# Will this change to a Trainium2 kernel pass its check?

The kernel runs 3 model parts in a row (gpt2xl, stablelm, starcoder3) on the 8 cores of one Trainium2 chip. It is written with Tile and Bass and kept as a source tree under src/, which a build step joins into one file. The check builds it, runs it in the instruction-level simulator with the race detector on, and compares the outputs with a reference. The source before the change passes.

## The change

~~~diff
--- a/src/common/exchange.py
+++ b/src/common/exchange.py
@@ -26,7 +26,7 @@
                               dma_engine_mask=peer.peer_dma_mask)
             else:
                 cc.wait_entry_barrier(synchronizes=[out])
-                cc.wait_inc(sem, sum(p.peer_dma_mask.bit_count() for p in peers), acquire=[out])
+                cc.wait_inc(sem, sum(p.peer_dma_mask.bit_count() for p in peers), acquire=[out[1:8]])
         m.nc.sync.dma_start(out[0], src)
 def opened(m, outs, sems):
     return m.tc.collective(replica_groups=CHIP, sems=sems, shared_outs=outs)
--- a/src/gpt2xl/exchanges.py
+++ b/src/gpt2xl/exchanges.py
@@ -5,7 +5,7 @@
         hi = lo + 16 * (blocks[1] - blocks[0])
         x.scatter(m.mixown[lo:hi, :, :], m.mix[half][:, blocks[0]:blocks[1], :], "R (S a) i f -> S (i a) R f")
 def gather_h2(m, x):
-    for dst, src in zip(m.h2T, (m.h2own[:, 0, 0:c.CUT], m.h2own[:, 0, c.CUT:], m.h2own[:, 1])):
+    for dst, src in zip(m.h2T, (m.h2own[:, 1, 0:c.CUT], m.h2own[:, 1, c.CUT:], m.h2own[:, 0])):
         x.gather(dst.rearrange("p r k t -> p r (k t)"), src.rearrange("p k t -> p (k t)"), "R p f -> S p R f")
 def scatter_part(m, x, b):
     x.scatter(m.recv[b], m.part[b % 2], "R (S a) n -> S (R a) n")
--- a/src/gpt2xl/plan.py
+++ b/src/gpt2xl/plan.py
@@ -3,9 +3,9 @@
 def place(m):
     p = m.arena.place
     m.hT = [p(f"hT{h}", "D", h * 9984, [128, c.KT, c.HALF]) for h in range(2)]
-    tiles = ((0, c.CUT), (5376, c.KT - c.CUT), (9984, c.KT))
+    tiles = ((9984, c.CUT), (15360, c.KT - c.CUT), (0, c.KT))
     m.h2T = [p(f"h2T{i}", "D", at, [128, 8, n, 48]) for i, (at, n) in enumerate(tiles)]
-    m.recv = [p(f"recv{b}", "D", b * 3200, [128, c.D]) for b in range(c.BLOCKS)]
+    m.recv = [p(f"recv{b}", "D", at, [128, c.D]) for b, at in enumerate((9984, 13184, 0, 3200, 6400, 9600))]
     m.wqk = [p(f"wqk{i}", "E", 3328 * i, [128, c.KT, 128]) for i in range(3)]
     m.wv = p("wv", "E", 9984, [128, c.KT, 192])
     m.w24 = p("w24", "E", 14976, [128, c.KT, 192])
--- a/src/gpt2xl/up.py
+++ b/src/gpt2xl/up.py
@@ -2,7 +2,7 @@
 from src.gpt2xl import config as c
 ACT = mybir.ActivationFunctionType
 def tokens(m, half, k):
-    if half:
+    if not half:
         return m.h2T[2][:, :, k, :]
     return m.h2T[0][:, :, k, :] if k < c.CUT else m.h2T[1][:, :, k - c.CUT, :]
 def leave(m, s, half, f, bank, read):
@@ -13,12 +13,12 @@
     mark = m.act.tick(m.nc.scalar.activation(dst, src, ACT.Gelu_apprx_tanh, bias=m.cols1[:, 56 + f:57 + f]))
     bank.freed = (mark,)
     s.last(m.act, bank.f32, hid, m.cols1)
-def run(m, s, half, banks, after_first=None):
-    for group in ((0, 1, 2, 3), (4, 5, 6)) if not half else [(f,) for f in range(c.FT)]:
+def run(m, s, half, banks, groups, after_first=None):
+    for group in groups:
         marks = {}
         for ks in (range(c.CUT), range(c.CUT, c.KT)):
             for f in group:
-                bank = banks[(c.FT * half + f) % len(banks)]
+                bank = banks[f % len(banks)]
                 w = m.wup[:, :, 128 * f:128 * f + 128] if f < 6 else m.wup6
                 if not ks[0]:
                     m.pe.wait(*bank.freed)
@@ -26,10 +26,10 @@
                     inst = m.nc.tensor.matmul(bank.f32[:, 0:c.HALF], w[:, k, :], tokens(m, half, k), start=k == 0, stop=k == c.KT - 1)
                 marks[f] = m.pe.tick(inst)
                 s.last(m.pe, bank.f32, m.wup if f < 6 else m.wup6)
-            s.last(m.pe, *(m.h2T[2:] if half else m.h2T[0:1 + (ks[0] > 0)]))
+            s.last(m.pe, *(m.h2T[0:1 + (ks[0] > 0)] if half else m.h2T[2:]))
             if after_first and ks[0]:
                 after_first(marks[group[0]])
                 after_first = None
         for f in group:
-            leave(m, s, half, f, banks[(c.FT * half + f) % len(banks)], marks[f])
+            leave(m, s, half, f, banks[f % len(banks)], marks[f])
 
--- a/src/schedule.py
+++ b/src/schedule.py
@@ -59,11 +59,9 @@
     def loads_of_the_next(mark):
         weights(m, s, [(m.wd2, "stablelm_w_down")], mark)
         hidden2.up_weights(m, s)
-        keys3.load(m, s, m.V3, "v_past")
-    with section(m, "up0") as s:
-        up.run(m, s, 0, m.bank[0:4], loads_of_the_next)
+        down2.load_selectors(m, s)
     with section(m, "up1") as s:
-        up.run(m, s, 1, m.bank[0:4])
+        up.run(m, s, 1, m.bank[0:4], ((0, 1, 2, 3), (4, 5, 6)), loads_of_the_next)
 def block(m, x, b, banks, before=None):
     with section(m, f"down{b}") as s:
         if before:
@@ -72,81 +70,88 @@
     exchanges.scatter_part(m, x, b)
 def gpt2xl_down(m, x):
     low, high = m.bank[0:4], m.bank[4:8]
-    block(m, x, 0, high, lambda s: project3.load(m, s))
-    block(m, x, 1, low, lambda s: down2.load_selectors(m, s))
-    block(m, x, 2, high)
-    centred = {}
-    def sums(s):
+    block(m, x, 0, high)
+    block(m, x, 1, low)
+    with section(m, "up0") as s:
+        up.run(m, s, 0, high, [(f,) for f in range(4)])
         mark = finish.run(m, s, (0, 1), low, c2.STATS, enter2.statistics(m, s))
-        centred[0] = enter2.centre(m, s, mark)
-    block(m, x, 3, low, sums)
-    with section(m, "turn2") as s:
-        enter2.turn(m, s, centred[0], m.bank[0])
+        centred = enter2.centre(m, s, mark)
+        up.run(m, s, 0, high, [(f,) for f in range(4, 7)])
+        enter2.turn(m, s, centred, low[0])
     enter2.gather(m, x)
     exchanges.send_y0(m, x)
-    block(m, x, 4, high, lambda s: project3.key_value_weights(m, s))
-    block(m, x, 5, low)
 def ahead(m, x):
+    low, high = m.bank[0:4], m.bank[4:8]
+    block(m, x, 5, high)
+    block(m, x, 2, low, lambda s: project3.load(m, s))
     with section(m, "ahead") as s:
-        weights(m, s, [(m.wo3, "starcoder3_w_o")])
-        wide = lambda name: m.ins["starcoder3_" + name][None, :].partition_broadcast(24)
-        m.stream.load(s, m.b3w, [(m.b3w[:, a:a + n], wide(name)) for a, name, n in ((0, "b_q", 384), (384, "b_k", 32), (416, "b_v", 32))])
         ready = ahead2.hidden(m, s, m.bank[4:7])
-        ahead2.down(m, s, 0, (m.bank[7], m.bank[0]), ready)
+        first = ahead2.down(m, s, 0, (m.bank[7], m.bank[0]), ready)
+        second = ahead2.down(m, s, 1, m.bank[1:3], ready)
+        first(s)
     enter3.gather_parts(m, x, 0)
     with section(m, "ahead_b") as s:
-        ahead2.down(m, s, 1, m.bank[1:3], ready)
+        second(s)
     enter3.gather_parts(m, x, 1)
+    block(m, x, 3, high, lambda s: enter3.selectors(m, s))
+    block(m, x, 4, low)
     m.todo.add(hidden2.units(m, m.bank[5:8]) + down2.units(m, (m.bank[7], m.bank[5], m.bank[6])))
-    with section(m, "finish_b") as s:
-        m.todo.fill(s, 3)
-        finish.run(m, s, (2, 3, 4, 5), m.bank[0:4], c1.CHUNKS)
-        enter3.selectors(m, s)
-        m.todo.fill(s, 4)
 def starcoder3_enter(m, x):
-    down2.scatter_a(m, x)
-    exchanges.gather_rest(m, x)
     with section(m, "rows3") as s:
         mark = enter3.sums(m, s, m.bank[4])
-        enter3.own_columns(m, s, mark)
+        weights(m, s, [(m.wo3, "starcoder3_w_o")])
+        m.todo.fill(s)
+        mark = enter3.spread(m, s, mark, m.bank[0])
+        m.todo.fill(s)
+        mark = enter3.centre(m, s, mark, m.bank[0])
+        h3 = enter3.turn(m, s, mark, m.bank[1])
+        project3.run(m, s, h3, m.bank[2])
+def starcoder3_wait(m, x):
+    project3.scatter(m, x)
+    down2.scatter_a(m, x)
+    with section(m, "finish_b") as s:
+        m.todo.fill(s, 2)
+        finish.run(m, s, (2, 3, 4, 5), m.bank[0:4], c1.CHUNKS)
+        m.todo.fill(s, 3)
+    exchanges.gather_rest(m, x)
+    exchanges.store_y0(m)
+    with section(m, "own3") as s:
+        enter3.own_columns(m, s)
         m.stream.load(s, m.bo3w, [(m.bo3w, m.ins["starcoder3_b_o"][None, :].partition_broadcast(24))])
-        m.todo.fill(s)
-        mark = enter3.centre(m, s, enter3.spread(m, s, mark, m.bank[0]), m.bank[0])
-        m.todo.fill(s)
-        project3.run(m, s, enter3.turn(m, s, mark, m.bank[1]), m.bank[2])
-    project3.scatter(m, x)
-    exchanges.store_y0(m)
-    with section(m, "wait3") as s:
-        m.todo.fill(s, 6)
-        m.todo.flush(s)
-    assert not m.todo.units
-    for n in range(2):
-        down2.scatter_b(m, x, n)
+        m.todo.fill(s, 3)
 def starcoder3_attend(m, x):
     past, new = m.bank[1:3], m.bank[3]
     with section(m, "scores3") as s:
+        turned = rotary3.key(m, s)
+        views, marks = scores3.past_scores(m, s, rotary3.query(m, s, m.bank[0]), past)
+        m.todo.fill(s)
+        new_mark = scores3.new_scores(m, s, rotary3.key_columns(m, s, m.bank[4], turned), new)
+        m.todo.flush(s)
         m.act.tick(m.nc.scalar.activation(m.warm, m.minus_half, mybir.ActivationFunctionType.Exp))
         s.last(m.act, m.warm, m.minus_half)
-        turned = rotary3.key(m, s)
-        views, marks = scores3.past_scores(m, s, rotary3.query(m, s, m.bank[0]), past)
-        new_mark = scores3.new_scores(m, s, rotary3.key_columns(m, s, m.bank[4], turned), new)
-        m.sp.wait(new_mark)
+        keys3.load(m, s, m.V3, "v_past", new_mark)
     exchanges.store_rest(m)
     with section(m, "values3") as s:
         mark = scores3.minus_max(m, s, views, marks, new_mark, new, past, m.bank[0])
+        m.todo.fill(s)
         marks = scores3.exponentials(m, s, views, mark, new, past)
-        values3.run(m, s, marks, m.bank[4], m.bank[5])
+        m.todo.fill(s, 3)
+        values3.run(m, s, marks, m.bank[4], m.bank[0])
+        m.todo.flush(s)
     values3.gather(m, x)
-    with section(m, "finish2") as s:
-        down2.finish(m, s, m.bank[0])
+    for n in range(2):
+        down2.scatter_b(m, x, n)
+    with section(m, "warm3") as s:
         warm.keep(m, s, m.bank[7], 8)
-    down2.send(m, x)
 def starcoder3_leave(m, x):
     with section(m, "output3") as s:
         output3.run(m, s, m.bank[6])
     output3.gather(m, x)
+    with section(m, "finish2") as s:
+        down2.finish(m, s, m.bank[0])
+    down2.send(m, x)
+    output3.store(m)
     down2.store(m)
-    output3.store(m)
 def phase(m, sems, outs, *stages):
     with exchange.opened(m, outs, sems) as cc:
         x = exchange.Phase(m, cc)
@@ -163,6 +168,7 @@
     phase(m, 5, [m.mixown, m.K24, m.V24], gpt2xl_attention)
     phase(m, 3, m.h2T, gpt2xl_middle)
     gpt2xl_up(m)
-    phase(m, 13, [*m.recv, m.h1T, m.y0all, m.p16, m.p8], gpt2xl_down, ahead)
-    phase(m, 12, [m.recvA, m.recvB, m.q72, m.kn, m.vn, m.mixall, m.y0rest, m.y1a, m.y1b, m.y2], starcoder3_enter, starcoder3_attend, starcoder3_leave)
+    phase(m, 5, [*m.recv[0:2], m.h1T, m.y0all], gpt2xl_down)
+    phase(m, 8, [*m.recv[2:6], m.p16, m.p8], ahead, starcoder3_enter)
+    phase(m, 12, [m.recvA, m.recvB, m.q72, m.kn, m.vn, m.mixall, m.y0rest, m.y1a, m.y1b, m.y2], starcoder3_wait, starcoder3_attend, starcoder3_leave)
 
--- a/src/stablelm/ahead.py
+++ b/src/stablelm/ahead.py
@@ -34,6 +34,8 @@
     chains = [[(m.hidA[0:c.frows(f), f, :], m.wd2[0:c.frows(f), f, a:a + 512], 0) for f in range(c.FT)] + residual(m, slice(0, 64), a)
               for a in (1024 * n, 1024 * n + 512)]
     outs, mark = gemm.beside(m, s, c.NA, 512, banks, chains, ready[0], later={3: ready[1]})
-    for g, line in enumerate((m.dve, m.act)):
-        flip.copied(m, s, line, m.partA[n][:, 512 * g:512 * g + 512], outs[g], mark, banks[g])
+    def follow(s):
+        for g, line in enumerate((m.dve, m.act)):
+            flip.copied(m, s, line, m.partA[n][:, 512 * g:512 * g + 512], outs[g], mark, banks[g])
+    return follow
 
--- a/src/stablelm/enter.py
+++ b/src/stablelm/enter.py
@@ -24,10 +24,10 @@
     mark = m.pe.tick(inst)
     s.last(m.pe, m.xhatl, m.ident, bank.f32)
     gain, bias = (m.cols2[:, a:a + 16].unsqueeze(2).to_broadcast([128, 16, 16]) for a in (0, 16))
-    m.dve.wait(mark)
     for j in range(2):
         part = ps.rearrange("p (k j a) -> p j k a", k=16, j=2)[:, j]
-        tmp = m.gained[:, j, :].rearrange("p (k a) -> p k a", k=16)
+        tmp = m.gained.rearrange("p (k a) -> p k a", k=16)
+        m.dve.wait(mark)
         mark = m.dve.tick(nc.vector.tensor_tensor(tmp, part, gain, ALU.mult))
         m.dve.wait(mark)
         mark = m.dve.tick(nc.vector.tensor_tensor(m.h1own[j], tmp, bias, ALU.add))
--- a/src/stablelm/plan.py
+++ b/src/stablelm/plan.py
@@ -7,14 +7,14 @@
     m.wgu = p("wgu", "C", 40960, [128, c.KT, 128])
     m.wd2 = p("wd2", "A", 0, [128, c.FT, c.D])
     m.sel = p("sel", "G", 14976, [96, c.NA + c.NB])
-    m.xhatl = p("xhatl", "D", 2048, [96, c.D])
-    m.gained = p("gained", "D", 0, [128, 2, 256], F32)
+    m.xhatl = p("xhatl", "E", 8192, [96, c.D])
+    m.gained = p("gained", "E", 12288, [128, 256], F32)
     m.h1own = [p(f"h1own{j}", "G", 13952 + 512 * j, [128, c.KT, 16]) for j in range(2)]
-    m.h1T = p("h1T", "F", 11136, [128, 16, 256])
-    m.siluA = p("siluA", "F", 3072, [128, c.FT, c.NA], F32)
+    m.h1T = p("h1T", "E", 0, [128, 16, 256])
+    m.siluA = p("siluA", "F", 11136, [128, c.FT, c.NA], F32)
     m.hidA = p("hidA", "B", 41504, [128, c.FT, c.NA])
     m.partA = [p(f"partA{n}", "F", 2048 * n, [64, c.D // 2]) for n in range(2)]
-    m.recvA = p("recvA", "F", 4736, [64, c.D])
+    m.recvA = p("recvA", "F", 12672, [64, c.D])
     m.hid2 = p("hid2", "G", 0, [128, c.FT, c.NB])
     m.silu = [p(f"silu{i}", "G", 1536 + 512 * i, [128, c.NB], F32) for i in range(2)]
     m.part2 = [p(f"part2{n}", "B", 2048 * n, [128, 1024]) for n in range(2)]
--- a/src/starcoder3/enter.py
+++ b/src/starcoder3/enter.py
@@ -7,10 +7,10 @@
     x.gather(m.p16[:, 1024 * n:1024 * n + 1024], m.partA[n][1:33:2, :], "R p n -> S (R p) n")
     x.gather(m.p8[64 * n:64 * n + 64, :], m.partA[n][33:49:2, :], "R p n -> S (R p) n")
 def selectors(m, s):
-    src = m.ident.rearrange("p (g t) -> p g t", g=4).unsqueeze(2).to_broadcast([128, 4, 4, 32])
-    mark = m.dve.tick(m.nc.vector.tensor_copy(m.spread.rearrange("p g (h t) -> p g h t", h=4), src))
-    s.last(m.dve, m.spread, m.ident)
-    return mark
+    for n, to in enumerate(m.spread):
+        src = m.ident[:, 64 * n:64 * n + 64].rearrange("p (g t) -> p g t", g=2).unsqueeze(2).to_broadcast([128, 2, 4, 32])
+        m.dve.tick(m.nc.vector.tensor_copy(to.rearrange("p g (h t) -> p g h t", h=4), src))
+    s.last(m.dve, *m.spread, m.ident)
 def sums(m, s, bank):
     m.pe.wait(*bank.freed)
     for g in range(4):
@@ -37,9 +37,9 @@
     at = 0
     for g, n in enumerate((2, 2, 1, 1)):
         out, src = bank.f32[:, at:at + 6 * n].rearrange("p (i n) -> p i n", n=6), m.st3.unsqueeze(1).to_broadcast([128, n, 6])
-        inst, at = m.nc.tensor.matmul(out, m.spread[:, g, :], src, start=not g, stop=False, skip_group_check=True), at + 6 * n
+        inst, at = m.nc.tensor.matmul(out, m.spread[g // 2][:, g % 2, :], src, start=not g, stop=False, skip_group_check=True), at + 6 * n
     mark = m.pe.tick(inst)
-    s.last(m.pe, m.spread, m.st3, bank.f32)
+    s.last(m.pe, *m.spread, m.st3, bank.f32)
     return mark
 def centre(m, s, mark, bank):
     m.dve.wait(mark)
@@ -48,8 +48,8 @@
     s.last(m.dve, m.mv3, bank.f32)
     root, _ = norm.scales(m, s, m.mv3, c.EPS, mark, bias=False)
     return norm.centred(m, s, m.dve, m.xhat3, m.x3, m.mv3, root)
-def own_columns(m, s, ready):
-    whole = m.stream.load(s, m.x3w, [(m.x3w[:, 512 * g:512 * g + 512], m.x3[c.tokens(g % 4), :]) for g in range(6)], ready, reads=(m.x3,))
+def own_columns(m, s):
+    whole = m.stream.load(s, m.x3w, [(m.x3w[:, 512 * g:512 * g + 512], m.x3[c.tokens(g % 4), :]) for g in range(6)], reads=(m.x3,))
     m.stream.load(s, m.x3own, [(m.x3own, m.x3w[:, bass.ds(m.pid * 384, 384)])], whole, reads=(m.x3w,))
 def turn(m, s, ready, bank):
     nc = m.nc
--- a/src/starcoder3/plan.py
+++ b/src/starcoder3/plan.py
@@ -6,10 +6,10 @@
     m.Kn = p("Kn", "E", 0, [128, c.PAIRS, c.NJ, 128])
     m.V3 = p("V3", "E", 0, [128, c.PAIRS, c.NJ, 128])
     m.w3 = p("w3", "B", 0, [128, c.KT, 448])
-    m.w3s = p("w3s", "F", 0, [128, 2, c.KT, 32])
+    m.w3s = p("w3s", "E", 13312, [128, 2, c.KT, 32])
     m.b3w = p("b3w", "B", 42272, [24, 448])
-    m.p16 = p("p16", "D", 0, [128, c.DIN])
-    m.p8 = p("p8", "D", 4096, [128, c.DIN // 2])
+    m.p16 = p("p16", "D", 12800, [128, c.DIN])
+    m.p8 = p("p8", "D", 16896, [128, c.DIN // 2])
     m.wo3 = p("wo3", "B", 21504, [128, c.KT, 384])
     m.gb3 = p("gb3", "K", 1408, [128, 12, 4])
     m.stage3 = p("stage3", "H", 1024, [12, 512])
@@ -19,41 +19,41 @@
 def enter(m, p):
     m.x3w = m.nc.dram_tensor("x3w", [c.T, c.D], BF16)[:, :]
     m.arena.whole[m.x3w.tensor.name] = m.x3w
+    m.x3 = p("x3", "D", 12800, [128, 512])
+    m.xhat3 = p("xhat3", "D", 13824, [128, 512])
+    m.gained3 = p("gained3", "D", 14848, [128, c.KT, 24], F32)
+    m.h3T = p("h3T", "D", 17152, [128, c.KT, 24])
+    m.spread = [p("spread0", "G", 13952, [128, 2, 128], F32), p("spread1", "D", 18944, [128, 2, 128], F32)]
+    m.st3 = p("st3", "K", 1952, [128, 6], F32)
+    m.mv3 = p("mv3", "K", 2272, [128, 4], F32)
+    m.q3 = p("q3", "B", 0, [24, 448], F32)
+    m.q3low = p("q3low", "B", 1792, [24, 448], F32)
+def attention(m, p):
+    m.q72 = p("q72", "F", 16768, [72, 128], F32)
+    m.kn = p("kn", "F", 17280, [3, 256], F32)
+    m.vn = p("vn", "F", 18304, [3, 256], F32)
+    m.mixall = p("mixall", "B", 39936, [128, 8, 72])
+    m.y2 = p("y2", "E", 0, [24, 8, 384])
+    m.y3low = p("y3low", "H", 3712, [24, 384], F32)
     m.y3 = p("y3", "D", 0, [24, 384])
     m.x3own = p("x3own", "D", 1024, [24, 384])
-    m.gained3 = p("gained3", "D", 4096, [128, c.KT, 24], F32)
-    m.x3 = p("x3", "D", 16640, [128, 512])
-    m.xhat3 = p("xhat3", "D", 17664, [128, 512])
-    m.spread = p("spread", "D", 10496, [128, 4, 128], F32)
-    m.st3 = p("st3", "K", 1952, [128, 6], F32)
-    m.mv3 = p("mv3", "K", 2272, [128, 4], F32)
-    m.h3T = p("h3T", "B", 39936, [128, c.KT, 24])
-    m.q3 = p("q3", "D", 8192, [24, 448], F32)
-    m.q3low = p("q3low", "H", 3712, [24, 448], F32)
-def attention(m, p):
-    m.y2 = p("y2", "E", 0, [24, 8, 384])
-    m.y3low = p("y3low", "H", 3712, [24, 384], F32)
-    m.mixc = p("mixc", "D", 18432, [128, 24, 24])
-    m.q72 = p("q72", "H", 0, [72, 128], F32)
-    m.kn = p("kn", "H", 512, [3, 256], F32)
-    m.vn = p("vn", "H", 1536, [3, 256], F32)
-    m.mixall = p("mixall", "H", 2560, [128, 8, 72])
-    m.vnb = p("vnb", "D", 12544, [3, 256])
-    m.turn = [p(f"turn{i}", "D", 13056 + 512 * i, [72, 128], F32) for i in range(2)]
+    m.turn = [p(f"turn{i}", "D", 6912 + 512 * i, [72, 128], F32) for i in range(2)]
     m.turn += [p(f"turn{i}", "D", i * 1024, [3, 256], F32) for i in (2, 3)]
-    m.qr = p("qr", "D", 14080, [72, 128])
-    m.kr = p("kr", "D", 14336, [3, 256])
-    m.qT3 = p("qT3", "D", 14848, [128, 72])
-    m.kT3 = p("kT3", "D", 15008, [128, 2, 3])
-    m.mx3 = [p(f"mx3{i}", "D", 15040 + 160 * i, [128, 72]) for i in range(3)]
-    m.snb = p("snb", "D", 15520, [3, 72])
-    m.diag = p("diag", "D", 15680, [72, 72])
-    m.neg72 = p("neg72", "D", 15840, [72, 1], F32)
-    m.bo3w = p("bo3w", "D", 15872, [24, 384])
-    m.P3 = p("P3", "D", 6400, [128, c.NJ, c.NS])
-    m.pnew = p("pnew", "D", 8000, [3, 72])
-    m.mixT3 = p("mixT3", "D", 9984, [128, 72])
-    m.rs = p("rs", "D", 10144, [128, 72], F32)
+    m.P3 = p("P3", "D", 4096, [128, c.NJ, c.NS])
+    m.pnew = p("pnew", "D", 5696, [3, 72])
+    m.mixT3 = p("mixT3", "D", 5856, [128, 72])
+    m.rs = p("rs", "D", 6016, [128, 72], F32)
+    m.vnb = p("vnb", "D", 6400, [3, 256])
+    m.qr = p("qr", "D", 7936, [72, 128])
+    m.kr = p("kr", "D", 9984, [3, 256])
+    m.qT3 = p("qT3", "D", 10496, [128, 72])
+    m.kT3 = p("kT3", "D", 10656, [128, 2, 3])
+    m.mx3 = [p(f"mx3{i}", "D", 10688 + 160 * i, [128, 72]) for i in range(3)]
+    m.snb = p("snb", "D", 11168, [3, 72])
+    m.diag = p("diag", "D", 11328, [72, 72])
+    m.neg72 = p("neg72", "D", 11488, [72, 1], F32)
+    m.bo3w = p("bo3w", "D", 11520, [24, 384])
+    m.mixc = p("mixc", "D", 14848, [128, 24, 24])
     m.cosb = p("cosb", "K", 3040, [72, 64])
     m.sinb = p("sinb", "K", 3168, [72, 64])
     m.ss = p("ss", "K", 3296, [72, 2, 64], F32)
--- a/src/starcoder3/project.py
+++ b/src/starcoder3/project.py
@@ -2,11 +2,14 @@
 from src.starcoder3 import config as c
 def load(m, s):
     short = [m.ins["starcoder3_" + n].rearrange("(g p j) n -> p g (j n)", g=6, j=4) for n in ("w_k", "w_v")]
-    m.stream.load(s, m.w3s, [(m.w3s[:, i].rearrange("p (g j) n -> p g (j n)", j=4), w) for i, w in enumerate(short)])
+    ready = m.stream.load(s, m.w3s, [(m.w3s[:, i].rearrange("p (g j) n -> p g (j n)", j=4), w) for i, w in enumerate(short)])
     w_q = m.ins["starcoder3_w_q"].rearrange("(g p j) n -> p g j n", g=6, j=4)
     m.stream.load(s, m.w3, [(m.w3[:, 4 * g:4 * g + 4, 0:384], w_q[:, g]) for g in range(6)])
-def key_value_weights(m, s):
-    m.pool.settle()
+    wide = lambda name: m.ins["starcoder3_" + name][None, :].partition_broadcast(24)
+    m.stream.load(s, m.b3w, [(m.b3w[:, a:a + n], wide(name)) for a, name, n in ((0, "b_q", 384), (384, "b_k", 32), (416, "b_v", 32))])
+    key_value_weights(m, s, ready)
+def key_value_weights(m, s, ready):
+    m.pool.wait(ready)
     for i in range(2):
         m.pool.tick(m.nc.gpsimd.tensor_copy(m.w3[:, :, 384 + 32 * i:416 + 32 * i], m.w3s[:, i]))
     s.last(m.pool, m.w3, m.w3s)
~~~

## Review

The change moves tiles, splits a phase and narrows one acquire to out[1:8]. What does src/common/exchange.py show about who writes slot 0 of a gather?

~~~text
$ cat -n src/common/exchange.py | sed -n '1,60p'
1	from concourse import mybir
2	from concourse.replica_groups import get_cc_xor_peer_info
3	CHIP = [list(range(8))]
4	class Phase:
5	    def __init__(self, m, cc):
6	        self.m, self.cc, self.used = m, cc, 0
7	    def slot(self):
8	        self.used += 1
9	        return self.cc.sems[self.used - 1]
10	    def gather(self, out, src, pattern, **sizes):
11	        sem = self.slot()
12	        inc = self.cc.remote_dma_broadcast_einops(out, src, remote_sem=sem, repeat=pattern, sizes=sizes)
13	        self.cc.wait_inc(sem, inc, acquire=[out])
14	    def scatter(self, out, src, pattern, **sizes):
15	        sem = self.slot()
16	        inc = self.cc.remote_dma_broadcast_einops(out, src, remote_sem=sem, rearrange=pattern, sizes=sizes)
17	        self.cc.wait_inc(sem, inc, acquire=[out])
18	    def to_rank0(self, out, src):
19	        cc, sem, m = self.cc, self.slot(), self.m
20	        peers = [get_cc_xor_peer_info(rank, rank) for rank in range(1, 8)]
21	        for arm in m.tc.SwitchCoreId([mybir.EngineType.Pool], n=256):
22	            rank = arm.logical % 8
23	            if rank:
24	                peer = get_cc_xor_peer_info(arm.logical, rank, node_id_4=arm.node_id_4)
25	                cc.remote_dma(out[rank], src, remote_sem=sem, pid=peer.peer_pid, routing_id=peer.peer_routing_id,
26	                              dma_engine_mask=peer.peer_dma_mask)
27	            else:
28	                cc.wait_entry_barrier(synchronizes=[out])
29	                cc.wait_inc(sem, sum(p.peer_dma_mask.bit_count() for p in peers), acquire=[out])
30	        m.nc.sync.dma_start(out[0], src)
31	def opened(m, outs, sems):
32	    return m.tc.collective(replica_groups=CHIP, sems=sems, shared_outs=outs)
~~~

Lines 18-30 of src/common/exchange.py show that slots 1-7 come from remote_dma and slot 0 from a local nc.sync dma_start after the switch, so out[0] is not filled remotely. What do the top 80 lines of src/schedule.py show about the phases?

~~~text
$ cat -n src/schedule.py | sed -n '1,80p'
1	from concourse import mybir
2	from src.common import consts, exchange, warm
3	from src.common.lines import section
4	from src.common.stream import tiled
5	from src.gpt2xl import attention, down, exchanges, finish, front, head24, loads, norm2, pads, project, up, vectors
6	from src.gpt2xl import config as c1
7	from src.stablelm import ahead as ahead2
8	from src.stablelm import config as c2
9	from src.stablelm import down as down2
10	from src.stablelm import enter as enter2
11	from src.stablelm import hidden as hidden2
12	from src.starcoder3 import constants as constants3
13	from src.starcoder3 import enter as enter3
14	from src.starcoder3 import keys as keys3
15	from src.starcoder3 import output as output3
16	from src.starcoder3 import project as project3
17	from src.starcoder3 import rotary as rotary3
18	from src.starcoder3 import scores as scores3
19	from src.starcoder3 import values as values3
20	def weights(m, s, names, *after):
21	    for dst, name in names:
22	        m.stream.load(s, dst, tiled(dst, m.ins[name]), *after)
23	def prologue(m):
24	    front.start(m)
25	    vectors.first(m)
26	    consts.make(m)
27	    scratch = m.mixT.rearrange("p k t -> p (k t)")
28	    consts.pick(m, scratch[:, 0:128].rearrange("p (r a) -> p r a", r=8))
29	    constants3.pick8(m, scratch[:, 128:192].rearrange("p (r a) -> p r a", r=8))
30	    constants3.make(m)
31	    pads.first(m)
32	def gpt2xl_attention(m, x):
33	    head24.gather(m, x)
34	    state = ({}, {}, {})
35	    attention.run_a(m, state)
36	    exchanges.scatter_mix(m, x, 0)
37	    attention.run_b(m, state)
38	    exchanges.scatter_mix(m, x, 1)
39	    with section(m, "own") as s:
40	        project.residual(m, s)
41	        constants3.signed_sine(m, s)
42	    with section(m, "b_down") as s:
43	        loads.bias_down(m, s)
44	    with section(m, "head24") as s:
45	        head24.attend(m, s, m.bank[0:5])
46	def gpt2xl_middle(m, x):
47	    with section(m, "project") as s:
48	        mixT = project.turned(m, s, m.bank[0:2])
49	        keys3.load(m, s, m.Kn, "k_past", m.pe.mark())
50	        hidden2.gate_weights(m, s)
51	        pads.repeated(m, s)
52	        mark = project.multiply(m, s, mixT, m.bank[2:6])
53	        norm2.run(m, s, mark, m.bank[6:8] + m.bank[0:2])
54	    exchanges.gather_h2(m, x)
55	    with section(m, "keys") as s:
56	        norm2.with_bias(m, s)
57	        keys3.turn(m, s, m.bank[2:6])
58	def gpt2xl_up(m):
59	    def loads_of_the_next(mark):
60	        weights(m, s, [(m.wd2, "stablelm_w_down")], mark)
61	        hidden2.up_weights(m, s)
62	        keys3.load(m, s, m.V3, "v_past")
63	    with section(m, "up0") as s:
64	        up.run(m, s, 0, m.bank[0:4], loads_of_the_next)
65	    with section(m, "up1") as s:
66	        up.run(m, s, 1, m.bank[0:4])
67	def block(m, x, b, banks, before=None):
68	    with section(m, f"down{b}") as s:
69	        if before:
70	            before(s)
71	        down.run(m, s, b, banks)
72	    exchanges.scatter_part(m, x, b)
73	def gpt2xl_down(m, x):
74	    low, high = m.bank[0:4], m.bank[4:8]
75	    block(m, x, 0, high, lambda s: project3.load(m, s))
76	    block(m, x, 1, low, lambda s: down2.load_selectors(m, s))
77	    block(m, x, 2, high)
78	    centred = {}
79	    def sums(s):
80	        mark = finish.run(m, s, (0, 1), low, c2.STATS, enter2.statistics(m, s))
~~~

Lines 165-166 of src/schedule.py gave the old order: both up halves precede every block. The change runs up1, blocks 0 and 1, then up0. What does src/gpt2xl/down.py show about the hidden half that each block reads?

~~~text
$ cat -n src/gpt2xl/down.py | sed -n '1,60p'
1	from src.common import flip
2	from src.gpt2xl import config as c
3	def run(m, s, b, banks):
4	    nc, at, hid, hid6 = m.nc, 128 * (c.place(b) % 3), m.hid[c.place(b) // 3], m.hid6[c.place(b) // 3]
5	    for n, (a, size) in enumerate(c.CHUNKS):
6	        m.pe.wait(*banks[n].freed)
7	        for f in range(6):
8	            nc.tensor.matmul(banks[n].f32[:, 0:size], hid[:, f, at:at + 128], m.wdn[:, f, a:a + size], start=f == 0, stop=False)
9	    marks = []
10	    for n, (a, size) in enumerate(c.CHUNKS):
11	        rows = slice(32 * n, 32 * n + 32)
12	        marks.append(m.pe.tick(nc.tensor.matmul(banks[n].f32[:, 0:size], hid6[rows, at:at + 128], m.wdn6[rows, :], start=False, stop=True,
13	                                                tile_position=(32 * n, 0))))
14	        s.last(m.pe, banks[n].f32)
15	    s.last(m.pe, hid, hid6, m.wdn, m.wdn6)
16	    for n, (a, size) in enumerate(c.CHUNKS):
17	        flip.copied(m, s, (m.dve, m.act)[n % 2], m.part[b % 2][:, a:a + size], banks[n].f32[:, 0:size], marks[n], banks[n])
~~~

Where does src/gpt2xl/plan.py place the tiles in arenas B, D, E, F and G, against which the moved tiles must be compared?

~~~text
$ cat -n src/gpt2xl/plan.py | sed -n '1,80p'
1	from src.common.arena import F32
2	from src.gpt2xl import config as c
3	def place(m):
4	    p = m.arena.place
5	    m.hT = [p(f"hT{h}", "D", h * 9984, [128, c.KT, c.HALF]) for h in range(2)]
6	    tiles = ((0, c.CUT), (5376, c.KT - c.CUT), (9984, c.KT))
7	    m.h2T = [p(f"h2T{i}", "D", at, [128, 8, n, 48]) for i, (at, n) in enumerate(tiles)]
8	    m.recv = [p(f"recv{b}", "D", b * 3200, [128, c.D]) for b in range(c.BLOCKS)]
9	    m.wqk = [p(f"wqk{i}", "E", 3328 * i, [128, c.KT, 128]) for i in range(3)]
10	    m.wv = p("wv", "E", 9984, [128, c.KT, 192])
11	    m.w24 = p("w24", "E", 14976, [128, c.KT, 192])
12	    m.xt = [p(f"xt{b}", "A", 3200 * b, [128, c.D]) for b in range(c.BLOCKS)]
13	    m.xhat = [p(f"centred{i}", "F", 3072 + 3200 * i, [128, c.D]) for i in range(3)]
14	    m.PT = [p(f"PT{i}", "F", 7680 + 4608 * i, [128, 6, c.HALF]) for i in range(2)]
15	    m.mix = [p(f"mix{h}", "F", 16896 + 1536 * h, [128, 3, 192]) for h in range(2)]
16	    m.mixown = p("mixown", "F", 0, [96, 8, 192])
17	    m.mixT = p("mixT", "F", 4096, [128, c.KT, 96])
18	    m.xhat2 = p("xhat2", "F", 7680, [96, c.D])
19	    m.h2own = p("h2own", "F", 10880, [128, 2, c.KT, 48])
20	    m.part = [p(f"part{i}", "F", 4736 + 3200 * i, [128, c.D]) for i in range(2)]
21	    m.QT = [p(f"QT{h}", "G", 2304 * h, [128, c.SLOTS, c.HALF]) for h in range(2)]
22	    m.KTr = [p(f"KTr{h}", "G", 4608 + 2304 * h, [128, c.SLOTS, c.HALF]) for h in range(2)]
23	    m.V = p("V", "G", 9216, [128, c.BLOCKS, c.SLOTS, 65])
24	    m.hid = [p(f"hid{h}", "G", 5376 * h, [128, 6, c.HALF]) for h in range(2)]
25	    m.hid6 = [p(f"hid6{h}", "G", 5376 * h + 4608, [128, c.HALF]) for h in range(2)]
26	    m.y0 = p("y0own", "G", 10752, [96, c.D])
27	    m.xres = p("xres", "H", 0, [96, c.D], F32)
28	    m.wo = p("wo", "A", 0, [128, c.KT, c.D])
29	    m.wup = p("wup", "B", 0, [128, c.KT, c.FF])
30	    m.wdn = p("wdn", "B", 21504, [128, 6, c.D])
31	    m.wdn6 = p("wdn6", "B", 40704, [128, 400])
32	    m.wup6 = p("wup6", "F", 13408, [128, c.KT, 128])
33	    m.rowd = p("rowd", "G", 10752, [96, c.D])
34	    m.stage1 = p("stage1", "H", 0, [26, 128])
35	    m.stage1b = p("stage1b", "H", 256, [3, 128])
36	    m.stage1c = p("stage1c", "H", 512, [33, 128])
37	    m.st = [p(f"st{i}", "K", at, [128, 4, 6], F32) for i, at in enumerate((2304, 2112))]
38	    m.mv = [p(f"mv{i}", "K", at, [128, 4], F32) for i, at in enumerate((2400, 2208))]
39	    m.mx = [p(f"mx{i}", "K", at, [128, 3, 2], F32) for i, at in enumerate((1760, 1824))]
40	    m.negm = p("negm", "K", 2432, [128, c.SLOTS, c.BLOCKS])
41	    m.rinv = [p(f"rinv{i}", "K", at, [128, 3], F32) for i, at in enumerate((2496, 2240))]
42	    m.bv = p("bv", "K", 2528, [128, 192])
43	    last_head(m, p)
44	def last_head(m, p):
45	    m.xown = p("xown", "C", 0, [96, c.D])
46	    m.rowb = p("rowb", "C", 3200, [96, c.D])
47	    m.hTown = p("hTown", "C", 6400, [128, c.KT, 96])
48	    m.b24 = p("b24", "C", 8896, [96, 192])
49	    m.qkv24 = p("qkv24", "C", 9280, [96, 192])
50	    m.kT24 = p("kT24", "C", 9664, [64, 96])
51	    m.tables = [p(f"table{i}", "C", 9856 + 3072 * i, [96, 768], F32) for i in range(2)]
52	    m.bounds = [p(f"bound{i}", "C", 16000 + 32 * i, [96, 1], F32) for i in range(4)]
53	    m.masks24 = [p(f"mask24{i}", "C", 16128 + 1536 * i, [96, 768]) for i in range(2)]
54	    m.K24 = p("K24", "C", 19200, [128, 8, 96])
55	    m.V24 = p("V24", "C", 20736, [96, 8, 65])
56	    m.qT24 = p("qT24", "C", 21792, [128, 96])
57	    m.P24 = p("P24", "C", 21984, [96, 8, 96])
58	    m.negm24 = p("negm24", "C", 23520, [96, 1])
59	    m.mx24 = p("mx24", "C", 23552, [96, 2], F32)
60	    m.rinv24 = p("rinv24", "C", 23584, [96, 1], F32)
61	    m.mix24 = p("mix24", "C", 23616, [96, 64])
~~~

How do section, tick, wait and last in src/common/lines.py order accesses across sections and inside one?

~~~text
$ cat -n src/common/lines.py | sed -n '1,80p'
1	from contextlib import contextmanager
2	class Line:
3	    def __init__(self, m, name, engine, step=1):
4	        self.name, self.e, self.sem, self.step = name, engine, m.tc.alloc_semaphore("line_" + name), step
5	        self.n, self.seen, self.part = 0, {}, None
6	    def tick(self, inst):
7	        inst.then_inc(self.sem, self.step)
8	        self.n += self.step
9	        return self, self.n, self.part
10	    def wait(self, *marks):
11	        for mark in marks:
12	            if mark is None or mark[2] != self.part or self.seen.get(mark[0].name, 0) >= mark[1]:
13	                continue
14	            self.seen[mark[0].name] = mark[1]
15	            self.e.wait_ge(mark[0].sem, mark[1])
16	    def mark(self):
17	        return self, self.n, self.part
18	    def settle(self):
19	        self.wait(self.mark())
20	class Section:
21	    def __init__(self, m, serial):
22	        self.m, self.ends, self.serial = m, {}, serial
23	    def last(self, line, *tensors):
24	        for t in tensors:
25	            name = t.tensor.name
26	            self.ends.setdefault(name, [self.m.arena.whole[name], {}])[1][line.name] = (line, line.n)
27	    def fill(self, done):
28	        for t, by in self.ends.values():
29	            for line, n in by.values():
30	                done.setdefault((line.sem, n), []).append(t)
31	        for line in self.m.lines:
32	            if line.n:
33	                done.setdefault((line.sem, line.n), [])
34	@contextmanager
35	def section(m, name):
36	    done, s = {}, Section(m, m.sections)
37	    m.sections += 1
38	    for line in m.lines:
39	        line.n, line.seen, line.part = 0, {}, s.serial
40	    with m.tc.tile_critical(name=name, done=done):
41	        yield s
42	        s.fill(done)
43	def make(m):
44	    nc = m.nc
45	    m.sections = 0
46	    m.pe, m.act, m.dve, m.pool, m.sp = (
47	        Line(m, n, e) for n, e in (("pe", nc.tensor), ("act", nc.scalar), ("dve", nc.vector), ("pool", nc.gpsimd), ("sp", nc.sync)))
48	    m.lines = [m.pe, m.act, m.dve, m.pool, m.sp]
~~~

src/common/lines.py lines 10-16 ignore a mark of another section, so order inside a section is by hand and order between sections rests on the done tensors. What does src/starcoder3/enter.py show about the users of spread, x3, p16 and the row sums that now run early?

~~~text
$ cat -n src/starcoder3/enter.py | sed -n '1,75p'
1	from concourse import bass, mybir
2	from src.common import norm
3	from src.common.consts import rows_of
4	from src.starcoder3 import config as c
5	ALU = mybir.AluOpType
6	def gather_parts(m, x, n):
7	    x.gather(m.p16[:, 1024 * n:1024 * n + 1024], m.partA[n][1:33:2, :], "R p n -> S (R p) n")
8	    x.gather(m.p8[64 * n:64 * n + 64, :], m.partA[n][33:49:2, :], "R p n -> S (R p) n")
9	def selectors(m, s):
10	    src = m.ident.rearrange("p (g t) -> p g t", g=4).unsqueeze(2).to_broadcast([128, 4, 4, 32])
11	    mark = m.dve.tick(m.nc.vector.tensor_copy(m.spread.rearrange("p g (h t) -> p g h t", h=4), src))
12	    s.last(m.dve, m.spread, m.ident)
13	    return mark
14	def sums(m, s, bank):
15	    m.pe.wait(*bank.freed)
16	    for g in range(4):
17	        m.nc.tensor.matmul(bank.f32[c.quadrant(g), :], rows_of(m, 0, 32), m.p16[:, 512 * g:512 * g + 512], start=True, stop=False,
18	                           tile_position=(0, 32 * g))
19	    for g in range(4):
20	        half, a = slice(g // 2 * 64, g // 2 * 64 + 64), g % 2 * 512
21	        inst = m.nc.tensor.matmul(bank.f32[c.quadrant(g), :], m.pick8[half, 0:32], m.p8[half, a:a + 512], start=False, stop=True,
22	                                  tile_position=(g // 2 * 64, 32 * g))
23	    mark = m.pe.tick(inst)
24	    s.last(m.pe, m.p16, m.p8, m.pick, m.pick8, bank.f32)
25	    m.act.wait(mark)
26	    a = m.act.tick(m.nc.scalar.copy(m.x3[64:128, :], bank.f32[64:128, :]))
27	    m.dve.wait(mark)
28	    d = m.dve.tick(m.nc.vector.tensor_copy(m.x3[0:64, :], bank.f32[0:64, :]))
29	    bank.freed = (a, d)
30	    m.dve.wait(a, d)
31	    mark = m.dve.tick(m.nc.vector.bn_stats(m.st3, m.x3))
32	    s.last(m.act, m.x3, bank.f32)
33	    s.last(m.dve, m.x3, m.st3, bank.f32)
34	    return mark
35	def spread(m, s, mark, bank):
36	    m.pe.wait(mark, *bank.freed)
37	    at = 0
38	    for g, n in enumerate((2, 2, 1, 1)):
39	        out, src = bank.f32[:, at:at + 6 * n].rearrange("p (i n) -> p i n", n=6), m.st3.unsqueeze(1).to_broadcast([128, n, 6])
40	        inst, at = m.nc.tensor.matmul(out, m.spread[:, g, :], src, start=not g, stop=False, skip_group_check=True), at + 6 * n
41	    mark = m.pe.tick(inst)
42	    s.last(m.pe, m.spread, m.st3, bank.f32)
43	    return mark
44	def centre(m, s, mark, bank):
45	    m.dve.wait(mark)
46	    mark = m.dve.tick(m.nc.vector.bn_aggr(m.mv3[:, 0:2], bank.f32[:, 0:36].rearrange("p (i n) -> p i n", n=6)))
47	    bank.freed = (mark,)
48	    s.last(m.dve, m.mv3, bank.f32)
49	    root, _ = norm.scales(m, s, m.mv3, c.EPS, mark, bias=False)
50	    return norm.centred(m, s, m.dve, m.xhat3, m.x3, m.mv3, root)
51	def own_columns(m, s, ready):
52	    whole = m.stream.load(s, m.x3w, [(m.x3w[:, 512 * g:512 * g + 512], m.x3[c.tokens(g % 4), :]) for g in range(6)], ready, reads=(m.x3,))
53	    m.stream.load(s, m.x3own, [(m.x3own, m.x3w[:, bass.ds(m.pid * 384, 384)])], whole, reads=(m.x3w,))
54	def turn(m, s, ready, bank):
55	    nc = m.nc
56	    xhat = m.xhat3.rearrange("t (p j) -> t j p", j=4)
57	    m.pe.wait(ready, *bank.freed)
58	    for j in range(4):
59	        inst = nc.tensor.transpose(bank.bf16[:, 128 * j:128 * j + 128], xhat[:, j, :], m.ident)
60	    m.dve.wait(m.pe.tick(inst))
61	    s.last(m.pe, m.xhat3, m.ident, bank.f32)
62	    ps = bank.bf16[:, 0:512].rearrange("p (j g t) -> p g j t", j=4, g=4)
63	    marks = []
64	    for g in (0, 2, 4):
65	        gain, bias = (m.gb3[:, v + g:v + g + 2, :].unsqueeze(3).to_broadcast([128, 2, 4, c.T]) for v in (0, 6))
66	        wide = lambda t: t[:, 4 * g:4 * g + 8, :].rearrange("p (g j) t -> p g j t", j=4)
67	        mark = m.dve.tick(nc.vector.tensor_tensor(wide(m.gained3), ps[:, g % 4:g % 4 + 2, :, 0:c.T], gain, ALU.mult))
68	        m.dve.wait(mark)
69	        marks.append(m.dve.tick(nc.vector.tensor_tensor(wide(m.h3T), wide(m.gained3), bias, ALU.add)))
70	    bank.freed = (mark,)
71	    s.last(m.dve, bank.f32, m.gained3, m.h3T, m.gb3)
72	    return marks
~~~

The fills now add up to 2 in rows3, 2 and 3 in finish_b, 3 in own3, 1 in scores3 and 1 and 3 in values3. How many units does src/stablelm/hidden.py give, and which tiles and banks do they use?

~~~text
$ cat -n src/stablelm/hidden.py | sed -n '1,70p'
1	from functools import partial
2	from concourse import mybir
3	from src.common import gemm
4	from src.common.stream import tiled
5	from src.stablelm import config as c
6	ACT = mybir.ActivationFunctionType
7	ALU = mybir.AluOpType
8	def gate_weights(m, s):
9	    m.stream.load(s, m.wg, tiled(m.wg, m.ins["stablelm_w_gate"][:, 0:640]))
10	def up_weights(m, s):
11	    g, u = m.ins["stablelm_w_gate"], m.ins["stablelm_w_up"]
12	    m.stream.load(s, m.wu, tiled(m.wu, u[:, 0:640]))
13	    m.stream.load(s, m.wgu, tiled(m.wgu[:, :, 0:64], g[:, 640:704]) + tiled(m.wgu[:, :, 64:128], u[:, 640:704]))
14	def units(m, banks):
15	    chains = [(f, up) for f in range(c.FT) for up in (False, True)][:2 * c.FT - 1]
16	    return [partial(chain, m, f, up, banks[n % len(banks)]) for n, (f, up) in enumerate(chains)]
17	def chain(m, f, up, bank, s):
18	    w, cols = (m.wgu, slice(0, 128)) if f == 5 else (m.wu if up else m.wg, slice(128 * f, 128 * f + 128))
19	    ps, tmp, r = bank.f32[:, 0:c.NB], m.silu[f % 2], c.frows(f)
20	    mark = gemm.chain(m, s, ps, bank, [(w[:, k, cols], m.h1T[:, 4:12, 16 * k:16 * k + 16]) for k in range(c.KT)])
21	    def follow(s):
22	        if not up:
23	            m.act.wait(mark, *m.silu_free[f % 2])
24	            m.silu_ready[f % 2] = m.act.tick(m.nc.scalar.activation(tmp[0:r, :], ps[0:r, :], ACT.Silu))
25	            bank.freed = (m.silu_ready[f % 2],)
26	            s.last(m.act, bank.f32, tmp)
27	        if up or f == 5:
28	            m.dve.wait(mark, m.silu_ready[f % 2])
29	            for here, there in ((slice(0, 64), slice(64, 128)), (slice(64, 128), slice(0, 64))):
30	                inst = m.nc.vector.tensor_tensor(m.hid2[0:r, f, there], tmp[0:r, here], ps[128 - r:128, here], ALU.mult)
31	            d = m.dve.tick(inst)
32	            bank.freed, m.silu_free[f % 2] = (d,), (d,)
33	            s.last(m.dve, bank.f32, tmp, m.hid2)
34	    return follow
~~~

q3 and q3low now lie at B 0 and 1792, inside w3. Does src/starcoder3/project.py wait for the reads of w3 before it writes them?

~~~text
$ cat -n src/starcoder3/project.py | sed -n '1,50p'
1	from src.common import gemm
2	from src.starcoder3 import config as c
3	def load(m, s):
4	    short = [m.ins["starcoder3_" + n].rearrange("(g p j) n -> p g (j n)", g=6, j=4) for n in ("w_k", "w_v")]
5	    m.stream.load(s, m.w3s, [(m.w3s[:, i].rearrange("p (g j) n -> p g (j n)", j=4), w) for i, w in enumerate(short)])
6	    w_q = m.ins["starcoder3_w_q"].rearrange("(g p j) n -> p g j n", g=6, j=4)
7	    m.stream.load(s, m.w3, [(m.w3[:, 4 * g:4 * g + 4, 0:384], w_q[:, g]) for g in range(6)])
8	def key_value_weights(m, s):
9	    m.pool.settle()
10	    for i in range(2):
11	        m.pool.tick(m.nc.gpsimd.tensor_copy(m.w3[:, :, 384 + 32 * i:416 + 32 * i], m.w3s[:, i]))
12	    s.last(m.pool, m.w3, m.w3s)
13	def run(m, s, ready, bank):
14	    pairs = [(m.ident[0:24, 0:24], m.b3w)] + [(m.h3T[:, k, :], m.w3[:, k, :]) for k in range(c.KT)]
15	    (low, high), mark = gemm.twins(m, s, 24, 448, bank, pairs, ready[0], later={9: ready[1], 17: ready[2]})
16	    gemm.summed(m, s, m.q3, low, high, m.q3low, mark, bank)
17	def scatter(m, x):
18	    x.scatter(m.q72, m.q3[:, 0:384].rearrange("t (h e) -> t h e", h=3), "R (S t) h e -> S (R t h) e")
19	    x.scatter(m.kn, m.q3[:, 384:416], "R (S t) n -> S t (R n)")
20	    x.scatter(m.vn, m.q3[:, 416:448], "R (S t) n -> S t (R n)")
~~~

What do gemm.twins and gemm.summed in src/common/gemm.py wait for, and which banks do they mark with last?

~~~text
$ cat -n src/common/gemm.py | sed -n '1,60p'
1	from concourse import mybir
2	def chain(m, s, out, bank, pairs, *ready, later=None):
3	    m.pe.wait(*ready, *bank.freed)
4	    n = len(pairs)
5	    for k, (lhsT, rhs, *at) in enumerate(pairs):
6	        m.pe.wait(*(later or {}).get(k, ()))
7	        to = out[:, at[0]:at[0] + rhs.shape[-1]] if at else out
8	        inst = m.nc.tensor.matmul(to, lhsT, rhs, start=k == 0, stop=k == n - 1)
9	    mark = m.pe.tick(inst)
10	    _listed(m, s, [bank], pairs)
11	    return mark
12	def _listed(m, s, banks, pairs):
13	    seen = set()
14	    for t in (*(bank.f32 for bank in banks), *(t for pair in pairs for t in pair[:2])):
15	        if t.tensor.name not in seen:
16	            seen.add(t.tensor.name)
17	            s.last(m.pe, t)
18	def twins(m, s, rows, cols, bank, pairs, *ready, later=None):
19	    parts = [bank.f32[a:a + rows, 0:cols] for a in (0, 64)]
20	    m.pe.wait(*ready, *bank.freed)
21	    n = len(pairs)
22	    for k, (lhsT, rhs) in enumerate(pairs):
23	        m.pe.wait((later or {}).get(k))
24	        inst = m.nc.tensor.matmul(parts[k % 2], lhsT, rhs, start=k < 2, stop=k >= n - 2, tile_position=(0, 64 * (k % 2)))
25	    mark = m.pe.tick(inst)
26	    _listed(m, s, [bank], pairs)
27	    return parts, mark
28	def beside(m, s, rows, cols, banks, chains, *ready, later=None):
29	    outs = [bank.f32[a:a + rows, 0:cols] for bank, a in zip(banks, (0, 64))]
30	    m.pe.wait(*ready, *banks[0].freed, *banks[1].freed)
31	    for k in range(max(map(len, chains))):
32	        m.pe.wait((later or {}).get(k))
33	        for g in range(2):
34	            for lhsT, rhs, *at in chains[g][k:k + 1]:
35	                a = at[0] if at else 0
36	                inst = m.nc.tensor.matmul(outs[g][:, a:a + rhs.shape[-1]], lhsT, rhs, start=k == 0, stop=k == len(chains[g]) - 1,
37	                                          tile_position=(lhsT.start_partition(), 64 * g))
38	    mark = m.pe.tick(inst)
39	    _listed(m, s, banks, [*chains[0], *chains[1]])
40	    return outs, mark
41	def summed(m, s, out, low, high, tmp, mark, bank):
42	    m.act.wait(mark)
43	    a = m.act.tick(m.nc.scalar.copy(tmp, low))
44	    m.dve.wait(a)
45	    d = m.dve.tick(m.nc.vector.tensor_tensor(out, tmp, high, mybir.AluOpType.add))
46	    bank.freed = (a, d)
47	    s.last(m.act, tmp, bank.f32)
48	    s.last(m.dve, out, tmp, bank.f32)
~~~

Which banks and tiles do scores3 and its steps use, given that todo units now run between them?

~~~text
$ cat -n src/starcoder3/scores.py | sed -n '1,75p'
1	from concourse import mybir
2	from src.starcoder3 import config as c
3	ACT = mybir.ActivationFunctionType
4	ALU = mybir.AluOpType
5	AX = mybir.AxisListType
6	SPLIT = (7, 4)
7	def past_scores(m, s, ready, past):
8	    marks, views = [], []
9	    m.pe.wait(ready)
10	    for i, n in enumerate(SPLIT):
11	        view = past[i].f32[:, 0:72 * n].rearrange("p (j n) -> p j n", n=72)
12	        m.pe.wait(*past[i].freed)
13	        for j in range(n):
14	            for a in range(c.PAIRS):
15	                inst = m.nc.tensor.matmul(view[:, j, 12 * a:12 * a + 12], m.KT3[:, a, 7 * i + j, :], m.qT3[:, 12 * a:12 * a + 12],
16	                                          start=j == 0 and a == 0, stop=False, skip_group_check=True)
17	        marks.append(m.pe.tick(inst))
18	        views.append(view)
19	    s.last(m.pe, m.KT3, m.qT3, *(b.f32 for b in past))
20	    return views, marks
21	def new_scores(m, s, ready, new):
22	    nc = m.nc
23	    m.pe.wait(ready, *new.freed)
24	    for g in range(2):
25	        nc.tensor.matmul(new.f32[0:3, 36 * g:36 * g + 36], m.kT3[:, g, :], m.qT3[:, 36 * g:36 * g + 36], start=not g, stop=False,
26	                         skip_group_check=True)
27	    mark = m.pe.tick(nc.tensor.matmul(new.f32[0:3, 0:72], m.ident[0:3, 0:3], m.mask3.rearrange("p g t h -> p (g t h)"),
28	                                      start=False, stop=False, skip_group_check=True))
29	    s.last(m.pe, m.qT3, m.kT3, m.ident, m.mask3, new.f32)
30	    return mark
31	def minus_max(m, s, views, marks, new_mark, new, past, turn):
32	    nc, v = m.nc, m.nc.vector
33	    m.act.wait(new_mark)
34	    snb = m.act.tick(nc.scalar.copy(m.snb, new.f32[0:3, 0:72]))
35	    s.last(m.act, m.snb, new.f32)
36	    for i in range(2):
37	        m.dve.wait(marks[i])
38	        mark = m.dve.tick(v.tensor_reduce(m.mx3[i], views[i].rearrange("p j n -> p n j"), AX.X, ALU.max))
39	    m.dve.wait(mark)
40	    mark = m.dve.tick(v.tensor_tensor(m.mx3[2], m.mx3[0], m.mx3[1], ALU.max))
41	    m.pe.wait(snb, mark, *turn.freed)
42	    nc.tensor.transpose(turn.bf16[0:72, 0:128], m.mx3[2], m.ident)
43	    m.dve.wait(m.pe.tick(nc.tensor.transpose(turn.bf16[0:72, 128:131], m.snb, m.ident[0:3, 0:3])))
44	    mark = m.dve.tick(v.tensor_reduce(m.neg72, turn.bf16[0:72, 0:131], AX.X, ALU.max, negate=True))
45	    turn.freed = (mark,)
46	    m.dve.wait(mark)
47	    mark = m.dve.tick(v.tensor_scalar(m.diag, m.ident[0:72, 0:72], m.neg72, None, ALU.mult))
48	    s.last(m.pe, m.mx3[2], m.snb, m.ident, turn.f32)
49	    s.last(m.dve, m.neg72, m.diag, m.ident, turn.f32, *m.mx3, *(b.f32 for b in past))
50	    return mark
51	def exponentials(m, s, views, mark, new, past):
52	    nc, out = m.nc, []
53	    m.pe.wait(mark)
54	    for i, n in enumerate(SPLIT):
55	        m.act.wait(m.pe.tick(nc.tensor.matmul(views[i], m.ones[0:72, :], m.diag.unsqueeze(1).to_broadcast([72, n, 72]),
56	                                              start=False, stop=True, skip_group_check=True)))
57	        out.append(m.act.tick(nc.scalar.activation(m.P3[:, 7 * i:7 * i + n, :], views[i], ACT.Exp, scale=c.SCALE)))
58	        past[i].freed = (out[-1],)
59	    ps = new.f32[0:3, 0:72]
60	    m.act.wait(m.pe.tick(nc.tensor.matmul(ps, m.ones[0:72, 0:3], m.diag, start=False, stop=True, skip_group_check=True)))
61	    out.append(m.act.tick(nc.scalar.activation(m.pnew, ps, ACT.Exp, scale=c.SCALE)))
62	    new.freed = (out[-1],)
63	    s.last(m.pe, m.ones, m.diag, new.f32, *(b.f32 for b in past))
64	    s.last(m.act, m.P3, m.pnew, new.f32, *(b.f32 for b in past))
65	    return out
~~~

hidden.py lines 14-16 give 11 units for FT 6 (FT still to be confirmed). Where are y0all and the block places defined, and who uses them?

~~~text
$ grep -rnE 'y0all|y0rest|y1a|y1b|silu_free =|^(FT|CUT|KT|FF|HALF|BLOCKS|STATS|NA|NB|DIN|NJ|PAIRS)\b|alloc_sbuf|p\("(pick|ident|cols|gb|warm|big|ones)|\bto_rank0|return \(b|, "[HF]", ' src
src/starcoder3/config.py:2:KT = 24
src/starcoder3/config.py:4:PAIRS, NJ = 6, 11
src/starcoder3/plan.py:9:    m.w3s = p("w3s", "F", 0, [128, 2, c.KT, 32])
src/starcoder3/plan.py:14:    m.gb3 = p("gb3", "K", 1408, [128, 12, 4])
src/starcoder3/plan.py:15:    m.stage3 = p("stage3", "H", 1024, [12, 512])
src/starcoder3/plan.py:16:    m.pick8 = p("pick8", "K", 3808, [128, 48])
src/starcoder3/plan.py:32:    m.q3low = p("q3low", "H", 3712, [24, 448], F32)
src/starcoder3/plan.py:35:    m.y3low = p("y3low", "H", 3712, [24, 384], F32)
src/starcoder3/plan.py:37:    m.q72 = p("q72", "H", 0, [72, 128], F32)
src/starcoder3/plan.py:38:    m.kn = p("kn", "H", 512, [3, 256], F32)
src/starcoder3/plan.py:39:    m.vn = p("vn", "H", 1536, [3, 256], F32)
src/starcoder3/plan.py:40:    m.mixall = p("mixall", "H", 2560, [128, 8, 72])
src/schedule.py:166:    phase(m, 13, [*m.recv, m.h1T, m.y0all, m.p16, m.p8], gpt2xl_down, ahead)
src/schedule.py:167:    phase(m, 12, [m.recvA, m.recvB, m.q72, m.kn, m.vn, m.mixall, m.y0rest, m.y1a, m.y1b, m.y2], starcoder3_enter, starcoder3_attend, starcoder3_leave)
src/common/arena.py:25:        self.slab = nc.alloc_sbuf_tensor("slab", [P, SLAB], mybir.dt.uint8)
src/common/arena.py:34:        t = self.nc.alloc_sbuf_tensor_at(name, list(shape), dtype, offset=self.base + start)[:]
src/common/tables.py:5:    m.ident = p("ident", "K", 0, [128, 128])
src/common/tables.py:8:    m.ones = p("ones", "K", 768, [128, 128])
src/common/tables.py:9:    m.cols1 = p("cols1", "K", 1024, [128, 64], F32)
src/common/tables.py:10:    m.cols2 = p("cols2", "K", 1280, [128, 32], F32)
src/common/tables.py:11:    m.pick = p("pick", "K", 4064, [128, 112])
src/common/tables.py:14:    m.warm = p("warm", "K", 1728, [128, 1], F32)
src/common/tables.py:15:    m.stage2 = p("stage2", "H", 768, [32, 128])
src/common/tables.py:17:    m.y0all = m.nc.dram_tensor("y0all", [8, 32, 1600], BF16)[:, :, :]
src/common/tables.py:18:    m.y0rest = m.nc.dram_tensor("y0rest", [512, 1600], BF16)[:, :]
src/common/tables.py:19:    m.y1a, m.y1b = (m.nc.dram_tensor(f"y1{n}", [rows, 2048], BF16)[:, :] for n, rows in (("a", 64), ("b", 128)))
src/common/exchange.py:18:    def to_rank0(self, out, src):
src/gpt2xl/config.py:2:BLOCKS, HALF = 6, 384
src/gpt2xl/config.py:3:KT = 13
src/gpt2xl/config.py:6:FF = 800
src/gpt2xl/config.py:7:FT = 7
src/gpt2xl/config.py:11:CUT = 7
src/gpt2xl/config.py:13:    return (b - 2) % 6
src/gpt2xl/norm2.py:6:CUT = 900
src/gpt2xl/exchanges.py:13:    x.to_rank0(m.y0all, m.y0[64:96, :])
src/gpt2xl/exchanges.py:16:        m.nc.sync.dma_start(m.outs[0][128 * b:128 * b + 128, :].rearrange("(r a) n -> r a n", r=8), m.y0all[:, 16 * b:16 * b + 16, :],
src/gpt2xl/exchanges.py:19:    x.gather(m.y0rest, m.y0[0:64, :], "R (i a) n -> S (i R a) n", i=4)
src/gpt2xl/exchanges.py:21:    m.nc.sync.dma_start(m.outs[0][256:768, :], m.y0rest, cond=m.pid == 0, max_dma_last_dim=1600)
src/gpt2xl/plan.py:13:    m.xhat = [p(f"centred{i}", "F", 3072 + 3200 * i, [128, c.D]) for i in range(3)]
src/gpt2xl/plan.py:14:    m.PT = [p(f"PT{i}", "F", 7680 + 4608 * i, [128, 6, c.HALF]) for i in range(2)]
(62 lines in all)
~~~

src/gpt2xl/config.py line 13 puts blocks 5, 0, 1 in half 1, so blocks 0 and 1 read the half written by up1. Finish now shares a section with up0: which tiles and banks does src/gpt2xl/finish.py touch, and with what waits?

~~~text
$ cat -n src/gpt2xl/finish.py | sed -n '1,60p'
1	from concourse import mybir
2	from src.common import gemm
3	from src.common.consts import rows_of
4	from src.gpt2xl import config as c
5	ALU = mybir.AluOpType
6	def run(m, s, blocks, banks, chunks, after=None):
7	    lo, n = 16 * c.place(blocks[0]), 16 * len(blocks)
8	    for i in range(0, len(chunks), 2):
9	        pair, use = chunks[i:i + 2], [banks[(i + g) % len(banks)] for g in range(2)]
10	        chains = [[(rows_of(m, 16 * j, n), m.recv[b][:, a:a + size]) for j, b in enumerate(blocks)] for a, size in pair]
11	        outs, read = gemm.beside(m, s, n, 512, use, chains)
12	        for g, (a, size) in enumerate(pair):
13	            m.dve.wait(read)
14	            out, x = m.y0[lo:lo + n, a:a + size], m.xres[lo:lo + n, a:a + size]
15	            mark = m.dve.tick(m.nc.vector.tensor_tensor(out, x, outs[g][:, 0:size], ALU.add))
16	            use[g].freed = (mark,)
17	            s.last(m.dve, use[g].f32, m.xres, m.y0)
18	            if after:
19	                mark = after(i + g, a, size, mark)
20	    return mark
~~~

finish.py shows waits between writers and readers inside its section, and finish reads xres at H 0 to 6400, which the moved q72, kn, vn, mixall and q3low no longer overlap. Not opened: tile.py's handling of same-byte tiles between sections, keys.py and wait_inc. Does the check accept the changed kernel?

## Verdict

1. The change runs up1, blocks 0 and 1, up0, then blocks 5, 2, 3, 4, splits one phase in two, moves tiles, delays V3 and narrows one acquire.
2. Halves: config.py place puts blocks 5, 0, 1 in half 1, so blocks 0 and 1 read what up1 wrote. recv0 and recv1 (D 9984 to 16384) lie clear of h2T[2] (D 0 to 9984), which up0 reads.
3. rows3: x3, xhat3, gained3 and h3T overlap p16 and p8, but sums waits for the PE mark first. q3 and q3low overlap w3, but gemm.summed waits for the mark of twins.
4. xres fills H 0 to 6400 and finish_b now runs inside the last phase; q72, kn, vn, mixall and q3low have left H.
5. V3 overlaps h1T. The last of 11 hidden units runs in scores3 before new_mark, for which the load is told to wait.
6. Slot 0 of y0all is written locally, so acquire out[1:8] covers the remote slots.
7. Weightiest and open: order between sections rests on Tile, including the delayed copy of partA[1] in ahead_b. keys.py was not read. Weighed as likely safe.

Forecast: passes.

## The check

~~~text
tile_stack_gpt2xl_stablelm_starcoder3.py: 46 modules, 1811 lines
Relative error of output 0 in the simulator: 3.959e-03
Relative error of output 1 in the simulator: 5.808e-03
Relative error of output 2 in the simulator: 6.412e-03
1 passed
~~~

## What the pass rests on

The kernel passed. The load of V3 (E 0 onward) in scores3 follows a hidden unit that reads h1T (E 0 to 8192) in that section. Does load in src/starcoder3/keys.py pass new_mark on to the stream, and how are its parts split?

~~~text
$ cat -n src/starcoder3/keys.py | sed -n '1,30p'
1	from src.common import flip
2	from src.starcoder3 import config as c
3	def load(m, s, dst, name, *after):
4	    src = m.ins["starcoder3_" + name].rearrange("t g (p j) e -> p g t (j e)", j=c.NJ)
5	    parts = [(dst[:, 3 * g:3 * g + 3, :, :].rearrange("p t j e -> p t (j e)"), src[:, g, :, :]) for g in range(2)]
6	    return m.stream.load(s, dst, parts, *after)
7	def turn(m, s, banks):
8	    flat, out = (t.rearrange("p a j e -> p (a j) e") for t in (m.Kn, m.KT3))
9	    for n in range(9):
10	        bank, w = banks[n % len(banks)], min(8, 66 - 8 * n)
11	        m.pe.wait(*bank.freed)
12	        for i in range(w):
13	            inst = m.nc.tensor.transpose(bank.bf16[:, 128 * i:128 * i + 128], flat[:, 8 * n + i, :], m.ident)
14	        mark = m.pe.tick(inst)
15	        s.last(m.pe, bank.f32, m.Kn, m.ident)
16	        dst = out[:, 8 * n:8 * n + w, :].rearrange("p a e -> p (a e)")
17	        flip.copied(m, s, (m.dve, m.act)[n % 2], dst, bank.bf16[:, 0:128 * w], mark, bank)
~~~

Which lines of the changed src/schedule.py name new_mark, so that the wait can be taken away alone?

~~~text
$ grep -rnE 'new_mark|keys3.load|todo' src/schedule.py
49:        keys3.load(m, s, m.Kn, "k_past", m.pe.mark())
98:    m.todo.add(hidden2.units(m, m.bank[5:8]) + down2.units(m, (m.bank[7], m.bank[5], m.bank[6])))
103:        m.todo.fill(s)
105:        m.todo.fill(s)
113:        m.todo.fill(s, 2)
115:        m.todo.fill(s, 3)
121:        m.todo.fill(s, 3)
127:        m.todo.fill(s)
128:        new_mark = scores3.new_scores(m, s, rotary3.key_columns(m, s, m.bank[4], turned), new)
129:        m.todo.flush(s)
132:        keys3.load(m, s, m.V3, "v_past", new_mark)
135:        mark = scores3.minus_max(m, s, views, marks, new_mark, new, past, m.bank[0])
136:        m.todo.fill(s)
138:        m.todo.fill(s, 3)
140:        m.todo.flush(s)
~~~

keys.py lines 3-6 hand every mark to stream.load, and schedule.py line 132 gives new_mark alone to the load of V3. Line 127 runs unit 11 of 15, the last hidden unit, in the same section. What does the check say once line 132 loses its mark?

The mark new_mark on line 132 of src/schedule.py holds the load of V3 (E 0 to 16896) until PE has passed the last hidden unit of line 127, which reads h1T (E 0 to 8192) in the same section. Sections order tiles only from outside, so without the mark nothing orders the DMA queue against these matmuls. The load should overwrite h1T before or while PE reads it, and the check should name V3 against h1T.

~~~diff
--- a/src/schedule.py
+++ b/src/schedule.py
@@ -129,7 +129,7 @@
         m.todo.flush(s)
         m.act.tick(m.nc.scalar.activation(m.warm, m.minus_half, mybir.ActivationFunctionType.Exp))
         s.last(m.act, m.warm, m.minus_half)
-        keys3.load(m, s, m.V3, "v_past", new_mark)
+        keys3.load(m, s, m.V3, "v_past")
     exchanges.store_rest(m)
     with section(m, "values3") as s:
         mark = scores3.minus_max(m, s, views, marks, new_mark, new, past, m.bank[0])
~~~

The build should pass and the run should fail with a data race between the DMA write of V3 and the PE read of h1T in scores3, likely with RaceCondition as its name.

~~~text
tile_stack_gpt2xl_stablelm_starcoder3.py: 46 modules, 1811 lines
E   concourse.bass_interp.WorkerRaceCondition: Worker process crashed during simulation: 1 (exit code 1), 2 (exit code 1), 3 (exit code 1), 4 (exit code 1), 5 (exit code 1), 6 (exit code 1), 7 (exit code 1), 8 (exit code 1)
E   Worker 1 raised bass_rust.RaceCondition: Single-core race (core 0)
E   READ(timed_kernel/h1T_201) without proper synchronization with prior op WRITE(timed_kernel/V3_218) that updates line_load3 to 160, but this READ only waited on line_load3 >= 144. The prior op is SDMA packets on HWDGE queue of SP (qSPDynamicHW) engines 0,1,2,3,4,5,6,7,8,9,10,11,12,13,14,15 (#95 on engine 0).
E   Prior Instruction I-3491 :  SP DMACopy wait:S[DMAHOSTGEN1_88]>=112 out=[dt.bfloat16@timed_kernel/V3_218_set:[[8448, 128], [1408, 3], [1, 1408]]] in=[dt.bfloat16@starcoder3_v_past_set:[[1408, 128], [360448, 3], [1, 1408]]] queue=qSPDynamicHW mode=Copy oob_is_err=True cce_op=AluOpType.bypass single_packet=False ant_dge_precooked=True  update:S[line_load3]+=16 layer=timed_kernel
E   Current Instruction I-3458 :  PE Matmult wait:S[line_dve]>=194 out=[dt.float32@bank6_set:[[512, 128], [1, 128]]] in=[dt.bfloat16@timed_kernel/h1T_201_set+1024:[[4096, 128], [256, 8], [1, 16]], dt.bfloat16@timed_kernel/wgu_194_set:[[2048, 128], [1, 128]]] start_tensor_calc=True stop_tensor_calc=False tile_size=(128, 128) tile_position=(0, 0)  layer=timed_kernel
E   Prior WRITE AP: PhysicalAccessPattern(ap=[[8448, 128], [1408, 3], [1, 1408]], offset=0, dtype=dt.bfloat16, dynamic_ap_info=None, memref='timed_kernel/V3_218', memsetref='timed_kernel/V3_218_set', shape_register=None, bass_ap=None)
E   Current READ AP: PhysicalAccessPattern(ap=[[4096, 128], [256, 8], [1, 16]], offset=1024, dtype=dt.bfloat16, dynamic_ap_info=None, memref='timed_kernel/h1T_201', memsetref='timed_kernel/h1T_201_set', shape_register=None, bass_ap=None)
E   Shadow view of prior WRITE:930
E   Shadow view of current READ:1842
E   Prior Instruction Traceback:
E     File "test_sim_stack_gpt2xl_stablelm_starcoder3.py", line 1161, in test_tile_stack_gpt2xl_stablelm_starcoder3
E       _rtest()
E     File "test_sim_stack_gpt2xl_stablelm_starcoder3.py", line 867, in test_tile_stack_gpt2xl_stablelm_starcoder3
E       _ret = tile_stack_gpt2xl_stablelm_starcoder3_kernel(tc, ins, outs)
E     File "src/main.py:30, in tile_stack_gpt2xl_stablelm_starcoder3_kernel
E       schedule__run(m)
E     File "src/schedule.py:173, in schedule__run
E       schedule__phase(m, 12, [m.recvA, m.recvB, m.q72, m.kn, m.vn, m.mixall, m.y0rest, m.y1a, m.y1b, m.y2], schedule__starcoder3_wait, schedule__starcoder3_attend, schedule__starcoder3_leave)
E     File "src/schedule.py:159, in schedule__phase
E       stage(m, x)
E     File "src/schedule.py:132, in schedule__starcoder3_attend
E       starcoder3_keys__load(m, s, m.V3, "v_past")
E     File "src/starcoder3/keys.py:6, in starcoder3_keys__load
E       return m.stream.load(s, dst, parts, *after)
E     File "src/common/stream.py:15, in load
E       mark = slot.tick(line.e.dma_start(to, src))
E   Current Instruction Traceback:
E     File "test_sim_stack_gpt2xl_stablelm_starcoder3.py", line 1161, in test_tile_stack_gpt2xl_stablelm_starcoder3
E       _rtest()
E     File "test_sim_stack_gpt2xl_stablelm_starcoder3.py", line 867, in test_tile_stack_gpt2xl_stablelm_starcoder3
E       _ret = tile_stack_gpt2xl_stablelm_starcoder3_kernel(tc, ins, outs)
E     File "src/main.py:30, in tile_stack_gpt2xl_stablelm_starcoder3_kernel
E       schedule__run(m)
E     File "src/schedule.py:173, in schedule__run
E       schedule__phase(m, 12, [m.recvA, m.recvB, m.q72, m.kn, m.vn, m.mixall, m.y0rest, m.y1a, m.y1b, m.y2], schedule__starcoder3_wait, schedule__starcoder3_attend, schedule__starcoder3_leave)
E     File "src/schedule.py:159, in schedule__phase
E       stage(m, x)
E     File "src/schedule.py:127, in schedule__starcoder3_attend
E       m.todo.fill(s)
E     File "src/common/backlog.py:9, in fill
...
E     File "src/common/gemm.py:8, in common_gemm__chain
E       inst = m.nc.tensor.matmul(to, lhsT, rhs, start=k == 0, stop=k == n - 1)
E   caused by RuntimeError: in instruction I-3458: OpDebugInfo(OpDebugInfoData { op_name: None, tensorizer_id: None, filename: Some("tile_stack_gpt2xl_stablelm_starcoder3.py"), lineno: Some(415), bass_funcname: Some("common_gemm__chain"), kernel_name: Some("test_tile_stack_gpt2xl_stablelm_starcoder3:timed_kernel"), 
E   (The other workers' errors are in this exception's `raised`, and on stderr.)
1 failed
~~~

## Why

In the changed kernel V3 and h1T both start at E 0, and section scores3 both runs a hidden unit that reads h1T (src/schedule.py line 127) and loads V3 (line 132). The mark new_mark, a PE tick issued after that unit's matmuls, is handed by src/starcoder3/keys.py to stream.load. With the mark the check passed; without it, worker 1 raised RaceCondition between the V3 write on SP's queue and the PE read of h1T. The runs do not isolate the other moved tiles, the reordered stages or the acquire of out[1:8]. In these runs, V3 and h1T sharing bytes within scores3 held with the mark and raced without it, while the source before the change, with h1T in zone F and V3 loaded in section up0, passed with no mark on that load.

Read before the verdict: src/common/exchange.py:1-60, src/schedule.py:1-80, src/gpt2xl/down.py:1-60, src/gpt2xl/plan.py:1-80, src/common/lines.py:1-80, src/starcoder3/enter.py:1-75, src/stablelm/hidden.py:1-70, src/starcoder3/project.py:1-50, src/common/gemm.py:1-60, src/starcoder3/scores.py:1-75, src/gpt2xl/finish.py:1-60.
